# Will this change to a Trainium2 kernel pass its check?

The kernel runs 3 model parts in a row (unet, rnnt, qwen05) on the 8 cores of one Trainium2 chip. It is written with Tile and Bass and kept as a source tree under src/, which a build step joins into one file. The check builds it, runs it in the instruction-level simulator with the race detector on, and compares the outputs with a reference. The source before the change passes.

## The change

~~~diff
--- a/src/common/attend.py
+++ b/src/common/attend.py
@@ -11,7 +11,7 @@
     values: list
     bias: object
     out: object
-def run(k, s, items, p, pt, soft, mask, scores, turns, outs, at, lag, by_act=lambda n: n % 3 != 1, beside=lambda s, step, late: None):
+def run(k, s, items, p, pt, soft, mask, scores, turns, outs, at, lag, by_act=lambda n: n % 3 != 1, fill=None, beside=lambda s, step, late: None):
     nc, banks = k.nc, k.arena.banks
     total = len(items)
     scored, peaks, exps, turned, copied, inverse, mixed, done = ([None] * total for _ in range(8))
@@ -42,6 +42,8 @@
             tiles, w = len(it.values), soft[0:rows, n, :]
             if n >= 2 and turns == outs:
                 s.pe.wait(s.dve, done[n - 2])
+            for _ in range(fill[1] if fill and n == 0 else 0):
+                nc.tensor.matmul(banks(turns[1]), lhsT=k.c.ident[:], rhs=fill[0][:, 0:512], start=True, stop=True)
             s.pe.wait(s.act, exps[n])
             turned[n] = s.pe.up(turn.blocks(k, bank, [p[n % len(p)][0:rows, r * 128 : r * 128 + 128] for r in range(tiles)], rows))
             s.dve.wait(s.act, exps[n])
@@ -55,6 +57,8 @@
             ps, w = banks(outs[n % 2])[0:rows, at : at + 64], soft[0:rows, n, :]
             if n >= 2 and turns != outs:
                 s.pe.wait(s.dve, done[n - 2])
+            for _ in range(fill[2] if fill else 0):
+                nc.tensor.matmul(banks(outs[n % 2])[:, 64:512], lhsT=k.c.ident[:], rhs=fill[0][:, 0:448], start=True, stop=True)
             s.pe.wait(*copied[n])
             mixed[n] = s.pe.up(matmul.accumulate(k, ps, ((pt[n % 2][:, r * rows : r * rows + rows], v) for r, v in enumerate(it.values))))
             s.dve.wait(s.pe, mixed[n])
--- a/src/common/stream.py
+++ b/src/common/stream.py
@@ -48,6 +48,9 @@
                     self.queue.dma_start(out=load.out, in_=load.source).then_inc(sem, 16)
                 counts[sem] = counts.get(sem, 0) + 16 * len(group)
                 done[(sem, counts[sem])] = [t[:] for t in {load.tensor.name: load.tensor for load in group}.values()]
+    def pause(self):
+        with self.tc.tile_critical(done={}):
+            self.queue.wait_ge(self.gate, self.opened)
     def beside(self, loads):
         tensors = {load.tensor.name: load.tensor for load in loads}.values()
         with self.tc.tile_critical(done={(self.landed, 16 * len(loads)): [t[:] for t in tensors]}):
--- a/src/qwen05/config.py
+++ b/src/qwen05/config.py
@@ -9,7 +9,8 @@
 HID = 608
 HT = ((0, 128), (128, 128), (256, 128), (384, 128), (512, 96))
 EPS = 1e-6
-FILL = 8
+FILL = 14
+STEP_FILL = (2, 1)
 ROW, MIX, PART, LANES = 0, 1, 2, 4
 OUT = 8
 FIRST = 640
--- a/src/qwen05/fold.py
+++ b/src/qwen05/fold.py
@@ -12,6 +12,8 @@
         for i in range(2):
             for b in range(2):
                 mm = k.nc.tensor.matmul(h.x[b], lhsT=self.p.fold[:, i, :], rhs=h.parts[i][:, cols[b]], start=False, stop=True, skip_group_check=True)
+                if self.last and i == b == 0:
+                    k.stream.open(mm)
         s.pe.up(mm)
         if self.last:
             for b, (line, copy) in enumerate(((s.dve, k.nc.vector.tensor_copy), (s.act, k.nc.scalar.copy))):
--- a/src/qwen05/heads.py
+++ b/src/qwen05/heads.py
@@ -3,7 +3,7 @@
 from src.qwen05 import config as cf
 class Heads(order.Stage):
     def __init__(self, k, p, h, w, norm=None, behind=False):
-        self.k, self.p, self.h, self.layer, self.norm, self.behind = k, p, h, w.layer, norm, behind
+        self.k, self.p, self.h, self.w, self.norm, self.behind = k, p, h, w, norm, behind
     def items(self):
         p, h, out = self.p, self.h, []
         for n in range(4):
@@ -12,12 +12,12 @@
             keys = [(0, cf.HALF * f.g, f.k[rows, :]) for f in p.halves[: h.g]] + [(0, cf.HALF * h.g, h.k[rows, 0:own])]
             values = [p.halves[r // 2].v[:, r % 2, rows] for r in range(t + 1)]
             q = h.q[rows, t % 2 * 128 : t % 2 * 128 + 128]
-            out.append(attend.Item(q=q, keys=keys, shape=(1, 128 * (t + 1)), masked=True, values=values, bias=p.bv[:, self.layer, rows], out=h.mix[t % 2][:, rows]))
+            out.append(attend.Item(q=q, keys=keys, shape=(1, 128 * (t + 1)), masked=True, values=values, bias=p.bv[:, self.w.layer, rows], out=h.mix[t % 2][:, rows]))
         return out
     def uses(self):
         k, p, h = self.k, self.p, self.h
         psum, known = k.arena.over(0, 2, 4, 6), [x for f in p.halves[: h.g + 1] for x in (f.k, f.v)]
-        parts = dict(pe=[h.q, *known, p.mask, k.c.ident, *p.p, *p.pt, *psum], act=[*psum, h.soft, *p.p, *p.pt], dve=[*psum, h.soft, *p.pt, p.bv])
+        parts = dict(pe=[h.q, self.w.v, *known, p.mask, k.c.ident, *p.p, *p.pt, *psum], act=[*psum, h.soft, *p.p, *p.pt], dve=[*psum, h.soft, *p.pt, p.bv])
         for line, tensors in (self.norm.uses() if self.norm else {}).items():
             parts[line] = parts.get(line, []) + tensors
         return parts
@@ -32,8 +32,9 @@
             if (step, late) in steps:
                 norm.step(s, steps[step, late])
         scores = [k.arena.pairs[x][:, b : b + 1, :] for x in (0, 3) for b in range(2)]
+        fill = (self.w.v[:].rearrange("p t c -> p (t c)"), *cf.STEP_FILL)
         by_act = (lambda n: n % 2 == 1) if norm else (lambda n: n > 1)
-        done = attend.run(k, s, self.items(), p.p, p.pt, h.soft, p.mask[:], scores, (4, 5), (2, 0), 0, 3, by_act, beside)
+        done = attend.run(k, s, self.items(), p.p, p.pt, h.soft, p.mask[:], scores, (4, 5), (2, 0), 0, 3, by_act, fill, beside)
         for t in range(2):
             s.finished(s.dve, done[3 - 2 * t], h.mix[t])
     def send(self):
--- a/src/schedule.py
+++ b/src/schedule.py
@@ -60,6 +60,7 @@
         k.store(0, u.slots, range(6))
         qwen_norm.first(k, q, r.yrows, r)
         qwen_layer.run(k, q, w, in_qwen)
+        k.stream.pause()
         for h in q.halves:
             k.store(2, h.slots, h.tiles)
 
~~~

## Review

The diff adds pause() and a new k.stream.open(mm) call in fold.py, both tied to the stream's gate and opened count. This look, taken from the stream.py hunk, asks how gate, opened and open() are set, who waits on the gate, and on which queue the wait of pause() stands.

~~~text
$ cat -n src/common/stream.py | sed -n '1,70p'
1	from typing import NamedTuple
2	from src.common.arena import BYTES
3	RING = 3
4	PIECE = 340_000
5	class Load(NamedTuple):
6	    tensor: object
7	    out: object
8	    source: object
9	def whole(tensor, source):
10	    return Load(tensor, tensor[:], source)
11	def size(load):
12	    n = BYTES[load.tensor.dtype]
13	    for x in load.out.shape:
14	        n *= x
15	    return n
16	def pieces(load):
17	    n, count = load.out.shape[1], -(-size(load) // PIECE)
18	    step = -(-n // count)
19	    return [Load(load.tensor, load.out[:, x : min(x + step, n)], load.source[:, x : min(x + step, n)]) for x in range(0, n, step)]
20	class Stream:
21	    def __init__(self, k):
22	        self.tc, self.queue = k.tc, k.nc.sync
23	        self.ring = [k.tc.alloc_semaphore(f"load{i}") for i in range(RING)]
24	        self.gate, self.opened, self.turn = k.tc.alloc_semaphore("gate"), 0, 0
25	        self.other, self.landed = k.nc.scalar, k.tc.alloc_semaphore("load_act")
26	    def open(self, inst):
27	        inst.then_inc(self.gate, 1)
28	        self.opened += 1
29	        return self.opened
30	    def send(self, groups, gates=()):
31	        gates, parts = [*gates] + [self.opened] * (len(groups) - len(gates)), []
32	        for gate, group in zip(gates, groups):
33	            if sum(size(load) for load in group) <= PIECE:
34	                parts.append((gate, group))
35	            else:
36	                parts += [(gate, [piece]) for load in group for piece in pieces(load)]
37	        done, counts, passed = {}, {}, 0
38	        with self.tc.tile_critical(done=done):
39	            for gate, group in parts:
40	                if gate > passed:
41	                    self.queue.wait_ge(self.gate, gate)
42	                    passed = gate
43	                sem = self.ring[self.turn % RING]
44	                self.turn += 1
45	                if counts.get(sem):
46	                    self.queue.wait_ge(sem, counts[sem])
47	                for load in group:
48	                    self.queue.dma_start(out=load.out, in_=load.source).then_inc(sem, 16)
49	                counts[sem] = counts.get(sem, 0) + 16 * len(group)
50	                done[(sem, counts[sem])] = [t[:] for t in {load.tensor.name: load.tensor for load in group}.values()]
51	    def beside(self, loads):
52	        tensors = {load.tensor.name: load.tensor for load in loads}.values()
53	        with self.tc.tile_critical(done={(self.landed, 16 * len(loads)): [t[:] for t in tensors]}):
54	            for load in loads:
55	                self.other.dma_start(out=load.out, in_=load.source).then_inc(self.landed, 16)
~~~

stream.py lines 26-29 show open() adding one to gate on the instruction given and to opened, and lines 31 and 41 have send() wait for gate on nc.sync, so pause() would block nc.sync. This look, from open in those lines, asks for each caller of the stream, for gate users, and for FILL.

~~~text
$ grep -rnE 'stream\.|\.open\(|\.gate|gates|FILL|self\.last|last=|\.pause' src
src/qwen05/down.py:23:                    k.stream.open(mm)
src/qwen05/config.py:12:FILL = 8
src/qwen05/layer.py:31:        joined(k, Fold(k, p, a, last=i == 1), Up(k, p, b, w, LAST, None if i else Norm(k, p, a, 2, BANK)), Table(k, "Exp"), Down(k, b, w))
src/qwen05/layer.py:32:    joined(k, Fold(k, p, b, last=True))
src/qwen05/project.py:28:                    k.stream.open(mm)
src/qwen05/plan.py:9:        self.gate, self.up = put(f"q{i}_wg", [128, 7, cf.HID], BF16), put(f"q{i}_wu", [128, 7, cf.HID], BF16)
src/qwen05/fold.py:4:    def __init__(self, k, p, h, last=False):
src/qwen05/fold.py:5:        self.k, self.p, self.h, self.last = k, p, h, last
src/qwen05/fold.py:8:        return dict(pe=[self.p.fold, *h.parts, h.bank]) | (dict(dve=[h.bank], act=[h.bank]) if self.last else {})
src/qwen05/fold.py:16:        if self.last:
src/qwen05/fold.py:21:        if self.last:
src/qwen05/up.py:14:        parts = dict(pe=[w.gate, w.up, h.ht, *pairs], act=[*pairs, *p.sg], dve=[*pairs, *p.sg, h.hid])
src/qwen05/up.py:26:            for b, wt in enumerate((w.gate, w.up)):
src/qwen05/load.py:18:    return [[whole(t, ins[n][i].rearrange(TILES, p=128))] for t, n in ((w.gate, "w_gate"), (w.up, "w_up"))]
src/schedule.py:19:    send = k.stream.send
src/schedule.py:34:            fill.run(k, k.arena.pairs[2], r.w_in, qwen_config.FILL)
src/schedule.py:48:    with tc.manual_schedule(), k.x.open(u.shared + q.shared):
src/schedule.py:50:        k.stream.beside(unet_load.third(k, u))
src/schedule.py:54:        gates = rnnt_layer.steps(k, r, u.y, u.yrows, u.yout)
src/schedule.py:56:        send(rnnt_load.fourth(k, r) + qwen_load.projections(k, w[0], 0), [*gates, gates[-1]])
src/common/stream.py:24:        self.gate, self.opened, self.turn = k.tc.alloc_semaphore("gate"), 0, 0
src/common/stream.py:27:        inst.then_inc(self.gate, 1)
src/common/stream.py:30:    def send(self, groups, gates=()):
src/common/stream.py:31:        gates, parts = [*gates] + [self.opened] * (len(groups) - len(gates)), []
src/common/stream.py:32:        for gate, group in zip(gates, groups):
src/common/stream.py:41:                    self.queue.wait_ge(self.gate, gate)
src/common/matmul.py:6:            k.stream.open(last)
src/common/exchange.py:30:        self.last = lanes
src/common/exchange.py:34:        for lane, (count, dsts) in self.last.items():
src/common/kernel.py:13:        self.stream, self.pid = stream.Stream(self), self.nc.sync.partition_id()
src/rnnt/first.py:23:        k.stream.open(lstm.seed(k, p))
src/rnnt/config.py:12:FILL = 8
src/rnnt/lstm.py:7:def gates(k, g, n):
src/rnnt/lstm.py:15:    out = gates(k, g, n)
src/rnnt/lstm.py:61:                                opened.append(k.stream.open(last))
src/rnnt/lstm.py:69:                count, ps = len(tiles), gates(k, g, n)
src/rnnt/layer.py:22:        fill.emit(k, k.arena.banks(6), p.w_in, cf.FILL)
src/unet/config.py:9:FILL = (5, 0, 4)
src/unet/project.py:29:                    k.stream.open(mm)
src/unet/plan.py:32:        self.mix, self.last = [put(f"u_mix{t}", [128, 64], BF16) for t in range(6)], put("u_last", [96, 128], BF16)
(43 lines in all)
~~~

The result lists opens in down.py:23, project.py:28, matmul.py:6, first.py:23, lstm.py:61 and unet/project.py:29, and FILL used at schedule.py:34. This look asks in which order sends, the qwen layers, pause() and the store are emitted, and which FILL is meant there.

~~~text
$ cat -n src/schedule.py | sed -n '14,66p'
14	from src.unet import plan as unet_plan
15	def run(tc, ins, outs):
16	    k = Kernel(tc, ins, outs)
17	    u, r, q = unet_plan.Plan(k), rnnt_plan.Plan(k), qwen_plan.Plan(k)
18	    w = [qwen_plan.Weights(k, i) for i in range(2)]
19	    send = k.stream.send
20	    def in_unet(stage):
21	        if stage == "conv1":
22	            send(unet_load.second(k, u) + rnnt_load.w_in(k, r, 0, 3) + qwen_load.mixed(k, w[0], 0, 0))
23	            qwen_tables.fixed(k, q)
24	        elif stage == "norm2":
25	            qwen_tables.vectors(k, q)
26	            qwen_tables.angles(k, q)
27	            rnnt_layer.prepare(k, r)
28	        elif stage == "conv2":
29	            send(rnnt_load.w_in(k, r, 3, 5) + qwen_load.mixed(k, w[0], 0, 1))
30	        elif stage == "heads":
31	            send(unet_load.fourth(k, u) + rnnt_load.second(k, r) + rnnt_load.third(k, r))
32	    def in_qwen(i, stage):
33	        if stage == "start":
34	            fill.run(k, k.arena.pairs[2], r.w_in, qwen_config.FILL)
35	        elif i == 0 and stage == "project a":
36	            send(qwen_load.up(k, w[0], 0)[:1])
37	        elif i == 0 and stage == "project b":
38	            send(qwen_load.up(k, w[0], 0)[1:] + qwen_load.down(k, w[0], 0))
39	        elif i == 0 and stage == "up a":
40	            k.rows(1, q.out1)
41	            send(qwen_load.projections(k, w[1], 1) + qwen_load.mixed(k, w[1], 1, 0) + qwen_load.mixed(k, w[1], 1, 1))
42	        elif i == 0 and stage == "up b":
43	            send(qwen_load.up(k, w[1], 1)[:1])
44	        elif i == 1 and stage == "project a":
45	            send(qwen_load.up(k, w[1], 1)[1:])
46	        elif i == 1 and stage == "project b":
47	            send(qwen_load.down(k, w[1], 1))
48	    with tc.manual_schedule(), k.x.open(u.shared + q.shared):
49	        send(unet_load.first(k, u) + qwen_load.vectors(k, q) + rnnt_load.first(k, r))
50	        k.stream.beside(unet_load.third(k, u))
51	        k.table("Silu")
52	        unet_layer.run(k, u, in_unet, lambda: (rnnt_layer.ahead(k, r), [r.w_back, r.state0, *k.arena.over(4)]))
53	        k.table("Sigmoid")
54	        gates = rnnt_layer.steps(k, r, u.y, u.yrows, u.yout)
55	        unet_layer.send(k, u)
56	        send(rnnt_load.fourth(k, r) + qwen_load.projections(k, w[0], 0), [*gates, gates[-1]])
57	        k.table("Exp")
58	        rnnt_layer.mlp(k, r)
59	        k.x.arrive(hold=True)
60	        k.store(0, u.slots, range(6))
61	        qwen_norm.first(k, q, r.yrows, r)
62	        qwen_layer.run(k, q, w, in_qwen)
63	        for h in q.halves:
64	            k.store(2, h.slots, h.tiles)
~~~

The earlier grep shows Fold built at qwen05/layer.py:31 with last=i == 1 and at line 32 with last=True, so two Fold stages would open the gate. This look asks in which order the layer emits heads, folds and sends, and what is joined with what.

~~~text
$ cat -n src/qwen05/layer.py | sed -n '1,40p'
1	from src.common.order import Table, joined
2	from src.qwen05.down import Down
3	from src.qwen05.fold import Fold
4	from src.qwen05.heads import Heads
5	from src.qwen05.mixed import Mixed
6	from src.qwen05.norm import Norm
7	from src.qwen05.project import Project
8	from src.qwen05.up import Up
9	FIRST, LAST = slice(0, 3), slice(3, 5)
10	BANK = 2
11	def run(k, p, weights, during):
12	    a, b = p.halves
13	    during(0, "start")
14	    for i, w in enumerate(weights):
15	        if i == 0:
16	            joined(k, Project(k, p, a, w), Heads(k, p, a, w, behind=True))
17	            during(i, "project a")
18	        else:
19	            joined(k, Project(k, p, a, w))
20	            during(i, "project a")
21	            joined(k, Fold(k, p, b), Heads(k, p, a, w, Norm(k, p, b, 2, BANK)))
22	        joined(k, Project(k, p, b, w))
23	        during(i, "project b")
24	        joined(k, Mixed(k, a, w), Heads(k, p, b, w, Norm(k, p, a, 2 * i + 1, BANK)))
25	        k.table("Silu")
26	        joined(k, Up(k, p, a, w, FIRST))
27	        during(i, "up a")
28	        joined(k, Mixed(k, b, w), Up(k, p, a, w, LAST, Norm(k, p, b, 2 * i + 1, BANK)), Down(k, a, w))
29	        joined(k, Up(k, p, b, w, FIRST))
30	        during(i, "up b")
31	        joined(k, Fold(k, p, a, last=i == 1), Up(k, p, b, w, LAST, None if i else Norm(k, p, a, 2, BANK)), Table(k, "Exp"), Down(k, b, w))
32	    joined(k, Fold(k, p, b, last=True))
~~~

schedule.py:62-64 puts pause() after the last fold, and layer.py:21,24 joins Heads with a Norm given bank 2, the bank that the out fill writes for even n. This look asks how heads.py places its beside norm steps and which line emits the tiles it claims.

~~~text
$ cat -n src/qwen05/heads.py | sed -n '1,50p'
1	from src.common import attend
2	from src.common import order
3	from src.qwen05 import config as cf
4	class Heads(order.Stage):
5	    def __init__(self, k, p, h, w, norm=None, behind=False):
6	        self.k, self.p, self.h, self.layer, self.norm, self.behind = k, p, h, w.layer, norm, behind
7	    def items(self):
8	        p, h, out = self.p, self.h, []
9	        for n in range(4):
10	            j, t = n % 2, h.tiles[1 - n // 2]
11	            rows, own = slice(j * cf.HEAD, (j + 1) * cf.HEAD), 128 * (t % 2 + 1)
12	            keys = [(0, cf.HALF * f.g, f.k[rows, :]) for f in p.halves[: h.g]] + [(0, cf.HALF * h.g, h.k[rows, 0:own])]
13	            values = [p.halves[r // 2].v[:, r % 2, rows] for r in range(t + 1)]
14	            q = h.q[rows, t % 2 * 128 : t % 2 * 128 + 128]
15	            out.append(attend.Item(q=q, keys=keys, shape=(1, 128 * (t + 1)), masked=True, values=values, bias=p.bv[:, self.layer, rows], out=h.mix[t % 2][:, rows]))
16	        return out
17	    def uses(self):
18	        k, p, h = self.k, self.p, self.h
19	        psum, known = k.arena.over(0, 2, 4, 6), [x for f in p.halves[: h.g + 1] for x in (f.k, f.v)]
20	        parts = dict(pe=[h.q, *known, p.mask, k.c.ident, *p.p, *p.pt, *psum], act=[*psum, h.soft, *p.p, *p.pt], dve=[*psum, h.soft, *p.pt, p.bv])
21	        for line, tensors in (self.norm.uses() if self.norm else {}).items():
22	            parts[line] = parts.get(line, []) + tensors
23	        return parts
24	    def emit(self, s):
25	        k, p, h, norm = self.k, self.p, self.h, self.norm
26	        for line, n in h.ready if self.behind else ():
27	            s.pe.wait(line, n)
28	        steps = {(0, False): 1, (1, True): 2} if norm else {}
29	        if norm:
30	            norm.step(s, 0)
31	        def beside(s, step, late):
32	            if (step, late) in steps:
33	                norm.step(s, steps[step, late])
34	        scores = [k.arena.pairs[x][:, b : b + 1, :] for x in (0, 3) for b in range(2)]
35	        by_act = (lambda n: n % 2 == 1) if norm else (lambda n: n > 1)
36	        done = attend.run(k, s, self.items(), p.p, p.pt, h.soft, p.mask[:], scores, (4, 5), (2, 0), 0, 3, by_act, beside)
37	        for t in range(2):
38	            s.finished(s.dve, done[3 - 2 * t], h.mix[t])
39	    def send(self):
40	        k, h = self.k, self.h
41	        if self.norm:
42	            self.norm.send()
43	        k.x.scatter([(h.lane + cf.MIX, h.mixes[16 * t : 16 * t + 16, :, :], h.mix[t][:]) for t in (1, 0)], "R (S s) d -> S s R d")
~~~

layer.py:10 and 24 hand bank 2 to the Norm that runs beside Heads, and the diff fills columns 64 to 512 of outs banks 2 and 0. This look asks which columns of bank 2 the Norm writes and reads, and on which step.

~~~text
$ cat -n src/qwen05/norm.py | sed -n '1,75p'
1	from concourse import mybir
2	from src.common import order
3	from src.common import roots
4	from src.common import turn
5	from src.qwen05 import config as cf
6	ALU, ACTF = mybir.AluOpType, mybir.ActivationFunctionType
7	class Norm:
8	    def __init__(self, k, p, h, gain, bank):
9	        self.k, self.p, self.h, self.gain, self.bank = k, p, h, gain, bank
10	    def uses(self):
11	        k, h, psum = self.k, self.h, self.k.arena.over(self.bank)
12	        return dict(pe=[h.h, k.c.ident, *psum], act=[h.bank, h.sq, h.norm, h.h], dve=[h.bank, h.norm, h.h, self.p.cols, *psum], pool=[h.norm, k.c.neg_half])
13	    def step(self, s, step):
14	        v, h, n = self.k.nc.vector, self.h, self.h.norm
15	        if step == 0:
16	            s.act.wait(s.pe, s.pe.n)
17	            s.dve.wait(s.act, s.act.up(self.k.nc.scalar.activation(
18	                out=h.sq[h.span, :], in_=h.both, func=ACTF.Square, scale=cf.C**-0.5, accum_out=n[h.span, 0:1])))
19	            for b in range(2):
20	                s.dve.up(v.tensor_copy(n[h.rows[b], 1:2], n[h.rows[1 - b], 0:1]))
21	            s.dve.own()
22	            s.pool.wait(s.dve, s.dve.up(v.tensor_scalar(
23	                out=n[h.span, 2:3], in0=n[h.span, 0:1], scalar1=n[h.span, 1:2], scalar2=cf.EPS, op0=ALU.add, op1=ALU.add)))
24	            self.rooted = roots.inverse(self.k, s, n[h.span, 3:4], n[h.span, 2:3], h.span.start)
25	        elif step == 1:
26	            s.dve.wait(s.pool, self.rooted)
27	            s.act.wait(s.pool, self.rooted)
28	            scale = [n[rows, 3:4] for rows in h.rows]
29	            self.scaled = [(s.dve, s.dve.up(v.tensor_scalar_mul(h.h[:, 0 : cf.WIDE], h.x[0], scale[0])))]
30	            self.scaled.append((s.act, s.act.up(self.k.nc.scalar.activation(out=h.h[:, cf.WIDE :], in_=h.x[1], func=ACTF.Copy, scale=scale[1]))))
31	        elif step == 2:
32	            for line, count in self.scaled:
33	                s.pe.wait(line, count)
34	            ps = self.k.arena.banks(self.bank)
35	            s.dve.wait(s.pe, s.pe.up(turn.blocks(self.k, ps, [h.h[:, t * 128 : t * 128 + 128] for t in range(cf.KT)], cf.ROWS)))
36	            ps = turn.view(ps, 128, cf.KT * cf.ROWS).rearrange("p (k s) -> p k s", s=cf.ROWS)
37	            gain = self.p.gains[:, self.gain, :].unsqueeze(2).broadcast_to([128, cf.KT, cf.ROWS])
38	            s.finished(s.dve, s.dve.up(v.tensor_tensor(out=h.cols[:], in0=ps, in1=gain, op=ALU.mult)), h.cols)
39	    def send(self):
40	        send(self.k, self.h)
41	def send(k, h, hold=False):
42	    k.x.gather([(h.lane + cf.ROW, h.ht[:].rearrange("p r k s -> p r (k s)"), h.cols[:].rearrange("p k s -> p (k s)"))], "R p f -> S p R f", hold)
43	def first(k, p, rows, work):
44	    nc, v, n, twice = k.nc, k.nc.vector, work.w, slice(0, cf.C - cf.FIRST)
45	    psum = k.arena.over(2)
46	    pe = [rows, work.scaled, k.c.ident, *psum, *k.arena.over(cf.X)]
47	    with order.section(k, act=[rows, work.sq, n], pe=pe, dve=[rows, work.sq, work.scaled, n, p.cols, *psum], pool=[n, k.c.neg_half]) as s:
48	        s.act.up(nc.scalar.activation(out=work.sq[:, twice.stop :], in_=rows[:, twice.stop :], func=ACTF.Square, scale=cf.C**-0.5, accum_out=n[:, 0:1]))
49	        s.dve.up(v.scalar_tensor_tensor(out=work.sq[:, twice], in0=rows[:, twice], scalar=2.0 / cf.C, in1=rows[:, twice], op0=ALU.mult, op1=ALU.mult, accum_out=n[:, 1:2]))
50	        s.dve.wait(s.act, s.act.n)
51	        s.dve.own()
52	        s.pool.wait(s.dve, s.dve.up(v.tensor_scalar(out=n[:, 2:3], in0=n[:, 0:1], scalar1=n[:, 1:2], scalar2=cf.EPS, op0=ALU.add, op1=ALU.add)))
53	        for h in p.halves:
54	            mine = k.c.ident[0:64, 32 * h.g : 32 * h.g + 32]
55	            for b, at, part in ((0, 0, slice(0, cf.WIDE)), (1, 0, slice(cf.WIDE, cf.FIRST)), (1, cf.FIRST - cf.WIDE, twice)):
56	                out = h.x[b][:, at : at + part.stop - part.start]
57	                s.pe.up(nc.tensor.matmul(out, lhsT=mine, rhs=rows[:, part], start=at == 0, stop=True, skip_group_check=True))
58	        s.dve.wait(s.pool, roots.inverse(k, s, n[:, 3:4], n[:, 2:3]))
59	        s.pe.wait(s.dve, s.dve.up(v.tensor_scalar_mul(work.scaled[:], rows[:], n[:, 3:4])))
60	        s.dve.wait(s.pe, s.pe.up(turn.blocks(k, k.arena.banks(2), [work.scaled[:, t * 128 : t * 128 + 128] for t in range(cf.FIRST // 128)], 64)))
61	        ps = turn.view(k.arena.banks(2), 128, cf.FIRST // 2).rearrange("p (k s) -> p k s", s=64)
62	        for h in p.halves:
63	            for lo, hi in ((0, 5), (5, 7)):
64	                gain = p.gains[:, 0, lo:hi].unsqueeze(2).broadcast_to([128, hi - lo, cf.ROWS])
65	                done = s.dve.up(v.tensor_tensor(out=h.cols[:, lo:hi, :], in0=ps[:, 0 : hi - lo, 32 * h.g : 32 * h.g + 32], in1=gain, op=ALU.mult))
66	            s.finished(s.dve, done, h.cols)
67	    for h in p.halves:
68	        send(k, h, hold=h.g == 1)
69	    k.x.gather([(cf.OUT, p.out1[t][:], rows[16 * t : 16 * t + 16, :]) for t in range(4)], "R s c -> S (R s) c")
~~~

The diff puts fill matmuls into attend.run in front of the turn of n == 0 and in front of each mixed product. This look, from those hunks, asks which waits of the tensor engine stand before them and when each beside step is emitted.

~~~text
$ cat -n src/common/attend.py | sed -n '1,75p'
1	from typing import NamedTuple
2	from concourse import mybir
3	from src.common import matmul
4	from src.common import turn
5	ALU, ACTF, AX = mybir.AluOpType, mybir.ActivationFunctionType, mybir.AxisListType
6	class Item(NamedTuple):
7	    q: object
8	    keys: list
9	    shape: tuple
10	    masked: bool
11	    values: list
12	    bias: object
13	    out: object
14	def run(k, s, items, p, pt, soft, mask, scores, turns, outs, at, lag, by_act=lambda n: n % 3 != 1, beside=lambda s, step, late: None):
15	    nc, banks = k.nc, k.arena.banks
16	    total = len(items)
17	    scored, peaks, exps, turned, copied, inverse, mixed, done = ([None] * total for _ in range(8))
18	    for step in range(total + lag + 1):
19	        n = step
20	        if n < total:
21	            it, ps, rows = items[n], scores[n % len(scores)], items[n].q.shape[1]
22	            (count, width), w = it.shape, soft[0:rows, n, :]
23	            view = ps[0:rows, 0:count, 0:width]
24	            for x, (b, first, keys) in enumerate(it.keys):
25	                more = it.masked and x == len(it.keys) - 1
26	                mm = nc.tensor.matmul(ps[0:rows, b, first : first + keys.shape[1]], lhsT=it.q, rhs=keys, start=True, stop=not more)
27	            if it.masked:
28	                mm = nc.tensor.matmul(ps[:, 0, width - 128 : width], lhsT=k.c.ident[:], rhs=mask, start=False, stop=True)
29	            scored[n] = s.pe.up(mm)
30	            s.dve.wait(s.pe, scored[n])
31	            peaks[n] = s.dve.up(nc.vector.tensor_reduce(out=w[:, 0:1], in_=view, axis=AX.XY, op=ALU.max, negate=True))
32	            beside(s, step, False)
33	            s.act.wait(s.dve, peaks[n])
34	            if n >= len(p):
35	                s.act.wait(s.pe, turned[n - len(p)])
36	            out = p[n % len(p)][0:rows, 0 : width * count].rearrange("p (b c) -> p b c", c=width)
37	            exps[n] = s.act.up(nc.scalar.activation(out=out, in_=view, func=ACTF.Exp, bias=w[:, 0:1], scale=1.0, accum_out=w[:, 1:2]))
38	        beside(s, step, True)
39	        n = step - lag
40	        if 0 <= n < total:
41	            it, bank, rows = items[n], banks(turns[n % 2]), items[n].q.shape[1]
42	            tiles, w = len(it.values), soft[0:rows, n, :]
43	            if n >= 2 and turns == outs:
44	                s.pe.wait(s.dve, done[n - 2])
45	            s.pe.wait(s.act, exps[n])
46	            turned[n] = s.pe.up(turn.blocks(k, bank, [p[n % len(p)][0:rows, r * 128 : r * 128 + 128] for r in range(tiles)], rows))
47	            s.dve.wait(s.act, exps[n])
48	            inverse[n] = s.dve.up(nc.vector.reciprocal(w[:, 2:3], w[:, 1:2]))
49	            line, copy = (s.act, nc.scalar.copy) if by_act(n) else (s.dve, nc.vector.tensor_copy)
50	            line.wait(s.pe, turned[n])
51	            copied[n] = line, line.up(copy(pt[n % 2][:, 0 : tiles * rows], turn.view(bank, 128, tiles * rows)))
52	        n = step - lag - 1
53	        if n >= 0:
54	            it, rows = items[n], items[n].q.shape[1]
55	            ps, w = banks(outs[n % 2])[0:rows, at : at + 64], soft[0:rows, n, :]
56	            if n >= 2 and turns != outs:
57	                s.pe.wait(s.dve, done[n - 2])
58	            s.pe.wait(*copied[n])
59	            mixed[n] = s.pe.up(matmul.accumulate(k, ps, ((pt[n % 2][:, r * rows : r * rows + rows], v) for r, v in enumerate(it.values))))
60	            s.dve.wait(s.pe, mixed[n])
61	            s.dve.wait(s.dve, inverse[n])
62	            done[n] = s.dve.up(nc.vector.scalar_tensor_tensor(out=it.out, in0=ps, scalar=w[:, 2:3], in1=it.bias, op0=ALU.mult, op1=ALU.add))
63	    return done
~~~

attend.py:45,53-59 show PE waiting for exps before the turn and for copied before the product, and norm.py:35-38 show DVE reading a turned view of bank 2; the fill stands ahead of the copied wait. This look, from w.v in the diff, asks where w.v, later weights and h.bank are placed.

~~~text
$ cat -n src/qwen05/plan.py | sed -n '1,70p'
1	from src.common.arena import BF16, F32
2	from src.qwen05 import config as cf
3	class Weights:
4	    def __init__(self, k, i):
5	        put = k.arena.region(f"qwen weights {i}")
6	        self.layer = i
7	        self.q, self.k, self.v = (put(f"q{i}_w{n}", [128, 7, 128], BF16) for n in "qkv")
8	        self.o = put(f"q{i}_wo", [128, 7, cf.C], BF16)
9	        self.gate, self.up = put(f"q{i}_wg", [128, 7, cf.HID], BF16), put(f"q{i}_wu", [128, 7, cf.HID], BF16)
10	        self.down = put(f"q{i}_wd", [128, 5, cf.C], BF16)
11	class Half:
12	    def __init__(self, k, put, first, shared, slots, g):
13	        self.g, self.tiles, self.lane = g, (2 * g, 2 * g + 1), cf.LANES * g
14	        name = lambda n: f"q{'ab'[g]}_{n}"
15	        [self.bank], at = k.arena.over(cf.X), 2 * cf.ROWS * g
16	        self.span, self.rows = slice(at, at + 2 * cf.ROWS), [slice(at + cf.ROWS * b, at + cf.ROWS * (b + 1)) for b in range(2)]
17	        self.both, self.x = k.arena.banks(cf.X)[self.span, 0 : cf.WIDE], [k.arena.banks(cf.X)[x, 0 : cf.WIDE] for x in self.rows]
18	        self.h, self.cols = put(name("h"), [cf.ROWS, cf.C], BF16), put(name("cols"), [128, cf.KT, cf.ROWS], BF16)
19	        self.sq, self.norm = put(name("sq"), [128, cf.WIDE], BF16), put(name("norm"), [128, 4], F32)
20	        self.ht = first(name("ht"), [128, 8, cf.KT, cf.ROWS], BF16)
21	        self.raw = [put(name(f"raw{i}"), [128, cf.HALF], BF16) for i in range(2)]
22	        self.t1 = [put(name(f"t1{i}"), [128, cf.HALF], BF16) for i in range(2)]
23	        self.t2 = [put(name(f"t2{i}"), [128, cf.HALF], BF16) for i in range(2)]
24	        self.q, self.k = put(name("q"), [128, cf.HALF], BF16), put(name("k"), [128, cf.HALF], BF16)
25	        self.vt, self.v = put(name("vt"), [128, cf.HALF], BF16), put(name("v"), [128, 2, 128], BF16)
26	        self.soft = put(name("soft"), [128, 4, 4], F32)
27	        self.mix = [put(name(f"mix{t}"), [128, 128], BF16) for t in range(2)]
28	        self.mixes, self.mixt = shared(name("mixes"), [cf.ROWS, 8, 128], BF16), put(name("mixt"), [128, 7, cf.ROWS], BF16)
29	        self.hid = put(name("hid"), [128, 5, cf.HALF], BF16)
30	        self.part = [put(name(f"part{t}"), [128, cf.C], BF16) for t in range(2)]
31	        self.parts = [shared(name(f"parts{t}"), [128, cf.C], BF16) for t in range(2)]
32	        self.slots = slots(name("slots"), [cf.ROWS, 8, cf.C], BF16)
33	        self.shared = [self.ht, self.mixes, *self.parts, self.slots]
34	class Plan:
35	    def __init__(self, k):
36	        put = k.arena.region("tables")
37	        self.mask, self.perm = put("q_mask", [128, 128], BF16), put("q_perm", [128, 128], BF16)
38	        self.same, self.fold = put("q_same", [128, 16], F32), put("q_fold", [128, 2, cf.ROWS], BF16)
39	        self.cos, self.sin = put("q_cos", [128, cf.T], BF16), put("q_sin", [128, cf.T], BF16)
40	        self.bv = put("q_bv", [128, 2, 128], BF16)
41	        self.rows, self.cols = put("q_rows", [4 + 4 * cf.KT, 128], BF16), put("q_cols", [128, 4 + 4 * cf.KT], F32)
42	        self.gains = self.cols[:, 4:].rearrange("p (n t) -> p n t", t=cf.KT)
43	        put = k.arena.region("angles")
44	        self.angles = [put(f"q_angle{i}", [128, 4, 32], BF16) for i in range(2)]
45	        self.angles4 = [put(f"q_angle4{i}", [128, 4, 4, 32], BF16) for i in range(2)]
46	        places = [k.arena.region(f"qwen half {g}") for g in range(2)]
47	        put = places[1]
48	        self.p = [put(f"q_p{i}", [128, 512], BF16) for i in range(4)]
49	        self.pt = [put(f"q_pt{i}", [128, 512], BF16) for i in range(2)]
50	        self.sg = [put(f"q_sg{i}", [128, cf.HALF], F32) for i in range(2)]
51	        others = [k.arena.region(f"qwen {name}") for name in ("first", "shared", "slots")]
52	        out = k.arena.region("rnnt out")
53	        self.halves = [Half(k, place, *others, g) for g, place in enumerate(places)]
54	        self.out1 = [out(f"q_out1{t}", [128, cf.FIRST], BF16) for t in range(4)]
55	        self.shared = [*self.out1, *(t for h in self.halves for t in h.shared)]
~~~

norm.py:35-36 show turn.blocks writing bank 2 and turn.view giving a view of it, with KT times ROWS columns, without the element type. This look asks for the definitions of blocks and view, and of banks, pairs and over, with the constants KT and ROWS, so that the bytes of bank 2 can be compared.

~~~text
$ grep -rnE 'def (blocks|view|over|banks)|self\.(banks|pairs)|bitcast|^(KT|ROWS|WIDE|C) =|KT,|ROWS =|is_transpose|transpose\(' src
src/qwen05/norm.py:37:            gain = self.p.gains[:, self.gain, :].unsqueeze(2).broadcast_to([128, cf.KT, cf.ROWS])
src/qwen05/config.py:2:C = 896
src/qwen05/config.py:3:KT = 7
src/qwen05/config.py:5:ROWS = 32
src/qwen05/config.py:6:WIDE = 448
src/qwen05/tables.py:36:            ps = k.arena.banks(5 + n).bitcast(BF16)
src/qwen05/tables.py:38:                mm = nc.tensor.transpose(ps[:, i * 128 : i * 128 + 128], wide[:, i, :, :].rearrange("p b c -> p (b c)"), k.c.ident[:])
src/qwen05/project.py:23:        turned = vt.bitcast(BF16)[:, 2 * cf.HALF : 3 * cf.HALF]
src/qwen05/project.py:51:            mm = nc.tensor.transpose(turned[:, r * 128 : r * 128 + 128], h.vt[:, r * 128 : r * 128 + 128], k.c.ident[:])
src/qwen05/plan.py:18:        self.h, self.cols = put(name("h"), [cf.ROWS, cf.C], BF16), put(name("cols"), [128, cf.KT, cf.ROWS], BF16)
src/qwen05/plan.py:20:        self.ht = first(name("ht"), [128, 8, cf.KT, cf.ROWS], BF16)
src/qwen05/plan.py:41:        self.rows, self.cols = put("q_rows", [4 + 4 * cf.KT, 128], BF16), put("q_cols", [128, 4 + 4 * cf.KT], F32)
src/qwen05/load.py:32:        loads.append(Load(p.rows, p.rows[at : at + cf.KT, :], ins[name][i].rearrange("(t p) -> t p", p=128)))
src/common/turn.py:2:def blocks(k, bank, sources, width):
src/common/turn.py:3:    ps = bank.bitcast(BF16)
src/common/turn.py:6:        last = k.nc.tensor.transpose(ps[0:q, i * width : i * width + p], src, k.c.ident[0:p, 0:p])
src/common/turn.py:8:def view(bank, rows, cols):
src/common/turn.py:9:    return bank.bitcast(BF16)[0:rows, 0:cols]
src/common/arena.py:40:        self.pairs = {n // 2: self.psum[n] for n in (0, 4, 6)}
src/common/arena.py:41:    def banks(self, n):
src/common/arena.py:43:    def over(self, *banks):
src/rnnt/config.py:1:C = 640
src/rnnt/config.py:3:KT = 5
src/rnnt/config.py:6:ROWS = SEQ * STEPS
src/rnnt/project.py:12:    done = [s.pe.up(mm) for mm in matmul.wide(k, outs, p.w_o, p.trail, cf.KT, cf.HALF)]
src/unet/config.py:2:C = 640
src/unet/config.py:4:KT = 5
src/unet/config.py:10:RESID, MIX, ROWS = 10, 5, 3
src/unet/norms.py:12:def banks(pair):
src/unet/norms.py:16:    k.x.gather([(cf.KT * x + t, out[:], p.h[x][t :: cf.KT, :]) for t, out in enumerate(p.every[x])], "R p t -> S (R p) t")
~~~

turn.py:3-9 show bf16 transposes, so seven 32-wide blocks take 224 columns times 2 bytes, bytes 0 to 448 of bank 2; the fill from column 64 of 4 bytes starts at byte 256. arena.py:40 was named for pairs. This look asks whether order.py adds waits that s.pe.wait does not show.

~~~text
$ cat -n src/common/order.py | sed -n '1,80p'
1	from contextlib import contextmanager
2	class Line:
3	    def __init__(self, tc, engine, name):
4	        self.engine, self.sem, self.n = engine, tc.alloc_semaphore(name), 0
5	    def up(self, inst):
6	        inst.then_inc(self.sem, 1)
7	        self.n += 1
8	        return self.n
9	    def wait(self, other, n):
10	        if n > 0:
11	            self.engine.wait_ge(other.sem, n)
12	    def own(self):
13	        self.wait(self, self.n)
14	class Lines:
15	    def __init__(self, tc):
16	        nc = tc.nc
17	        self.pe, self.act, self.dve = Line(tc, nc.tensor, "pe"), Line(tc, nc.scalar, "act"), Line(tc, nc.vector, "dve")
18	        self.pool = Line(tc, nc.gpsimd, "pool")
19	        self.early = []
20	    def finished(self, line, n, *tensors):
21	        self.early.append((line, n, tensors))
22	@contextmanager
23	def section(k, **uses):
24	    done, lines = {}, k.lines
25	    lines.early = []
26	    for name in uses:
27	        getattr(lines, name).n = 0
28	    with k.tc.tile_critical(done=done):
29	        yield lines
30	        for line, n, tensors in [(getattr(lines, e), getattr(lines, e).n, t) for e, t in uses.items()] + lines.early:
31	            done.setdefault((line.sem, n), []).extend(t[:] for t in tensors)
32	def joined(k, *stages):
33	    uses = {}
34	    for stage in stages:
35	        for line, tensors in stage.uses().items():
36	            uses[line] = uses.get(line, []) + tensors
37	    with section(k, **uses) as s:
38	        for stage in stages:
39	            stage.emit(s)
40	    for stage in stages:
41	        stage.send()
42	class Stage:
43	    def __init__(self, k):
44	        self.k = k
45	    def uses(self):
46	        return {}
47	    def send(self):
48	        pass
49	class Table(Stage):
50	    def __init__(self, k, func):
51	        self.k, self.func = k, func
52	    def emit(self, s):
53	        self.k.table(self.func)
~~~

plan.py:5-10 put w.v in the region "qwen weights" of its layer and plan.py:15 puts h.bank in cf.X. This look, from arena.py:40-43 and region, asks who else lies in the bytes of w.v and which banks over(0, 2, 4, 6) names.

~~~text
$ cat -n src/common/arena.py | sed -n '1,75p'
1	from concourse import mybir
2	F32, BF16 = mybir.dt.float32, mybir.dt.bfloat16
3	BYTES = {F32: 4, BF16: 2}
4	BANK = 512
5	KB = 1024
6	SIZE = 207 * KB + 512
7	REGIONS = {
8	    "consts": (0, 1.75),
9	    "tables": (1.75, 12.5),
10	    "unet weights": (12.5, 27.5),
11	    "rnnt rows": (12.5, 15.25),
12	    "qwen first": (15.25, 22.5),
13	    "rnnt weights": (27.5, 109),
14	    "unet gathers": (54, 62),
15	    "unet convs": (62, 68.5),
16	    "qwen weights 1": (27.5, 70.5),
17	    "qwen half 0": (70.75, 97.75),
18	    "qwen shared": (97.75, 109),
19	    "qwen half 1": (109, 141.5),
20	    "unet work": (109, 145.5),
21	    "rnnt work": (109, 141.5),
22	    "rnnt vectors": (145.5, 151.5),
23	    "rnnt state": (165.5, 166.25),
24	    "rnnt out": (22.5, 27.5),
25	    "unet slots": (151.75, 161.75),
26	    "qwen weights 0": (162, 205),
27	    "zeros": (162, 164),
28	    "unet more": (164, 165.5),
29	    "angles": (205, 207.5),
30	    "unet out": (205, 206.25),
31	    "qwen slots": (162, 190),
32	}
33	class Arena:
34	    def __init__(self, tc):
35	        self.nc = tc.nc
36	        self.slab = self.nc.alloc_sbuf_tensor("arena", [128, SIZE], mybir.dt.uint8)
37	        self.base = self.nc.sbuf_base - SIZE
38	        sizes = {0: 2, 2: 1, 3: 1, 4: 2, 6: 2}
39	        self.psum = {n: self.nc.alloc_psum_tensor(f"banks{n}", [128, count, BANK], F32) for n, count in sizes.items()}
40	        self.pairs = {n // 2: self.psum[n] for n in (0, 4, 6)}
41	    def banks(self, n):
42	        return self.psum[n][:, 0, :] if n in self.psum else self.psum[n - 1][:, 1, :]
43	    def over(self, *banks):
44	        return [t for n, t in self.psum.items() if not banks or {n, n + t.shape[1] - 1} & set(banks)]
45	    def region(self, name):
46	        return Region(self, *(int(kb * KB) for kb in REGIONS[name]))
47	class Region:
48	    def __init__(self, arena, at, end):
49	        self.arena, self.at, self.end = arena, at, end
50	    def __call__(self, name, shape, dtype):
51	        size = BYTES[dtype]
52	        for n in shape[1:]:
53	            size *= n
54	        at, self.at = self.at, self.at + -(-size // 32) * 32
55	        assert at % 32 == 0 and self.at <= self.end, (name, self.at / KB, self.end / KB)
56	        return self.arena.nc.alloc_sbuf_tensor_at(name, list(shape), dtype, offset=self.arena.base + at)
~~~

stream.py:53 passes a filled done to tile_critical and stream.py:38 one that line 50 fills inside the block, while pause() passes one that stays empty. This look asks where the libraries define tile_critical and how they handle done, so that an empty mapping can be judged for a refusal by the build.

~~~text
$ grep -rnE 'def tile_critical|tile_critical\(|done( is|:| or|\.items|=| not)|if (not )?done' lib/concourse
(library or docs, not printed)
~~~

The grep did not show how an empty done is handled beyond tile_rust.pyi:849-854 allowing a mapping or None, so a refusal of pause() stays open. arena.py:16-26 shows no live half or shared region in the bytes of weights 1, and order.py:9-11 adds no hidden wait. Does the check confirm that the out fill for item 0 races with the Norm read of bank 2?

## Verdict

1. The change adds idle matmuls to attend.run, opens the gate in the last folds and makes nc.sync wait for it before the final stores.
2. Bank 2 weighs most. With a Norm (layer.py:21,24), norm.py:35-38 transposes into bank 2 at step (1, True), then DVE reads it: 7 times 32 bf16 columns, bytes 0 to 448 (turn.py:3-9). The fill for item 0 writes fp32 columns 64 to 512, from byte 256. Bytes 256 to 448 are shared.
3. Before, the product of item 0 stood behind s.pe.wait(*copied[0]) (attend.py:58). With a Norm, heads.py:35 gives copied[0] to DVE, which makes that copy after the Norm read.
4. Now the fill stands ahead of that wait. PE has waited for exps[0] and exps[1]; exps[1] needs peaks[1], which DVE makes before the Norm read. exps[2] comes later. order.py:9-11 adds nothing, so nothing orders the write after the read.
5. Bank 0 fills follow exps[0], the last read of score 0, on PE. Columns 0 to 64 are untouched.
6. w.v: arena.py:16-26 gives weights 1 no overlap with the Qwen halves; "qwen slots" overlaps weights 0, its arrival time unread. Open.
7. Bank 5 fill beside Project (layer.py:16): Project's banks unread. Open.
8. Gate: PE increments in program order; the empty done is unread. Open, likely harmless.

Forecast: data race.

## The check

~~~text
tile_stack_unet_rnnt_qwen05.py: 47 modules, 1544 lines
E   concourse.bass_interp.WorkerRaceCondition: Worker process crashed during simulation: 1 (exit code 1), 2 (exit code 1), 3 (exit code 1), 4 (exit code 1), 6 (exit code 1)
E   Worker 1 raised bass_rust.PsumBankConflict: PSUM bank conflict (core 0): PE WRITE(banks2) and the earlier DVE READ(banks2) both use PSUM bank 2, partitions 0-31, and nothing orders them: the earlier instruction is DVE instruction #192 and engine PE is only synchronized with DVE instructions through #191. Two engines may not access one 2048-byte PSUM bank within the same 32-partition quadrant at the same time, reads included and whether or not their bytes overlap (here partitions 0-127 on DVE and 0-127 on PE): the bank is one single-ported RAM per partition and the hardware does not arbitrate. On trn2 the NEFF runs to completion and NRT reports TRAINIUM_NC_ERROR_TYPE_PSUM_COLLISION (NRT_EXEC_COMPLETED_WITH_ERR, code 1004), a colliding read can return corrupted data and a colliding Activation or DVE write is mostly dropped; measured for every pairing of a PE write, an Activation read or write and a DVE read or write in one block, clean across quadrants and across banks. Order the two with a semaphore wait, or put them on different banks. (neuron-cc's scheduler fences such pairs, in
E   Prior Instruction I-2448 : DVE TensorTensor wait:S[collective_0_88]>=112 out=[dt.bfloat16@timed_kernel/qa_cols_225_set:[[224, 128], [1, 224]]] in=[dt.bfloat16@banks2_set:[[1024, 128], [1, 224]], dt.float32@timed_kernel/q_cols_211_set+11:[[32, 128], [1, 7], [0, 32]]] op=AluOpType.mult  update:S[dve]++1 layer=timed_kernel
E   Current Instruction I-2483 :  PE Matmult out=[dt.float32@banks2_set+64:[[512, 128], [1, 448]]] in=[dt.bfloat16@timed_kernel/q0_wv_282_set:[[896, 128], [1, 448]], dt.bfloat16@timed_kernel/ident_95_set:[[128, 128], [1, 128]]] start_tensor_calc=True stop_tensor_calc=True tile_size=(128, 128) tile_position=(0, 0)  layer=timed_kernel
E   Prior READ AP: PhysicalAccessPattern(ap=[[1024, 128], [1, 224]], offset=0, dtype=dt.bfloat16, dynamic_ap_info=None, memref='banks2', memsetref='banks2_set', shape_register=None, bass_ap=None)
E   Current WRITE AP: PhysicalAccessPattern(ap=[[512, 128], [1, 448]], offset=64, dtype=dt.float32, dynamic_ap_info=None, memref='banks2', memsetref='banks2_set', shape_register=None, bass_ap=None)
E   Prior Instruction Traceback:
E     File "test_sim_stack_unet_rnnt_qwen05.py", line 1161, in test_tile_stack_unet_rnnt_qwen05
E       _rtest()
E     File "test_sim_stack_unet_rnnt_qwen05.py", line 867, in test_tile_stack_unet_rnnt_qwen05
E       _ret = tile_stack_unet_rnnt_qwen05_kernel(tc, ins, outs)
E     File "src/main.py:6, in tile_stack_unet_rnnt_qwen05_kernel
E       schedule__run(tc, ins, outs)
E     File "src/schedule.py:62, in schedule__run
E       qwen05_layer__run(k, q, w, in_qwen)
E     File "src/qwen05/layer.py:24, in qwen05_layer__run
E       common_order__joined(k, qwen05_mixed__Mixed(k, a, w), qwen05_heads__Heads(k, p, b, w, qwen05_norm__Norm(k, p, a, 2 * i + 1, qwen05_layer__BANK)))
E     File "src/common/order.py:39, in common_order__joined
E       stage.emit(s)
E     File "src/qwen05/heads.py:37, in emit
E       done = common_attend__run(k, s, self.items(), p.p, p.pt, h.soft, p.mask[:], scores, (4, 5), (2, 0), 0, 3, by_act, fill, beside)
E     File "src/common/attend.py:38, in common_attend__run
E       beside(s, step, True)
E     File "src/qwen05/heads.py:33, in beside
E       norm.step(s, steps[step, late])
E     File "src/qwen05/norm.py:38, in step
E       s.finished(s.dve, s.dve.up(v.tensor_tensor(out=h.cols[:], in0=ps, in1=gain, op=qwen05_norm__ALU.mult)), h.cols)
E   Current Instruction Traceback:
E     File "test_sim_stack_unet_rnnt_qwen05.py", line 1161, in test_tile_stack_unet_rnnt_qwen05
E       _rtest()
E     File "test_sim_stack_unet_rnnt_qwen05.py", line 867, in test_tile_stack_unet_rnnt_qwen05
E       _ret = tile_stack_unet_rnnt_qwen05_kernel(tc, ins, outs)
E     File "src/main.py:6, in tile_stack_unet_rnnt_qwen05_kernel
E       schedule__run(tc, ins, outs)
E     File "src/schedule.py:62, in schedule__run
E       qwen05_layer__run(k, q, w, in_qwen)
E     File "src/qwen05/layer.py:24, in qwen05_layer__run
E       common_order__joined(k, qwen05_mixed__Mixed(k, a, w), qwen05_heads__Heads(k, p, b, w, qwen05_norm__Norm(k, p, a, 2 * i + 1, qwen05_layer__BANK)))
E     File "src/common/order.py:39, in common_order__joined
E       stage.emit(s)
...
E       done = common_attend__run(k, s, self.items(), p.p, p.pt, h.soft, p.mask[:], scores, (4, 5), (2, 0), 0, 3, by_act, fill, beside)
E     File "src/common/attend.py:61, in common_attend__run
E       nc.tensor.matmul(banks(outs[n % 2])[:, 64:512], lhsT=k.c.ident[:], rhs=fill[0][:, 0:448], start=True, stop=True)
E   (The other workers' errors are in this exception's `raised`, and on stderr.)
1 failed
~~~

## Finding the cause

The run confirms the race: instruction I-2483, a PE matmul at attend.py:61, writes bank 2 while PE is synchronized with DVE only through instruction 191, and the DVE read of norm.py:38 is instruction 192. This look asks which conflicts the other workers raised, in the printed errors of check.log, and whether any names another bank, engine or tensor.

~~~text
$ grep -rnE 'raised |conflict \(core|RaceCondition|Deadlock|deadlock|uninitialized' check.log
349:E   concourse.bass_interp.WorkerRaceCondition: Worker process crashed during simulation: 1 (exit code 1), 2 (exit code 1), 3 (exit code 1), 4 (exit code 1), 6 (exit code 1)
350:E   Worker 1 raised bass_rust.PsumBankConflict: PSUM bank conflict (core 0): PE WRITE(banks2) and the earlier DVE READ(banks2) both use PSUM bank 2, partitions 0-31, and nothing orders them: the earlier instruction is DVE instruction #192 and engine PE is only synchronized with DVE instructions through #191. Two en
~~~

The output puts the Norm read at DVE instruction 192 and the last DVE instruction known to PE at 191. This look at the changed attend.py asks which recorded DVE count, already made when PE reaches line 60, comes after that Norm read and before copied[0].

~~~text
$ cat -n src/common/attend.py | sed -n '28,67p'
28	                mm = nc.tensor.matmul(ps[:, 0, width - 128 : width], lhsT=k.c.ident[:], rhs=mask, start=False, stop=True)
29	            scored[n] = s.pe.up(mm)
30	            s.dve.wait(s.pe, scored[n])
31	            peaks[n] = s.dve.up(nc.vector.tensor_reduce(out=w[:, 0:1], in_=view, axis=AX.XY, op=ALU.max, negate=True))
32	            beside(s, step, False)
33	            s.act.wait(s.dve, peaks[n])
34	            if n >= len(p):
35	                s.act.wait(s.pe, turned[n - len(p)])
36	            out = p[n % len(p)][0:rows, 0 : width * count].rearrange("p (b c) -> p b c", c=width)
37	            exps[n] = s.act.up(nc.scalar.activation(out=out, in_=view, func=ACTF.Exp, bias=w[:, 0:1], scale=1.0, accum_out=w[:, 1:2]))
38	        beside(s, step, True)
39	        n = step - lag
40	        if 0 <= n < total:
41	            it, bank, rows = items[n], banks(turns[n % 2]), items[n].q.shape[1]
42	            tiles, w = len(it.values), soft[0:rows, n, :]
43	            if n >= 2 and turns == outs:
44	                s.pe.wait(s.dve, done[n - 2])
45	            for _ in range(fill[1] if fill and n == 0 else 0):
46	                nc.tensor.matmul(banks(turns[1]), lhsT=k.c.ident[:], rhs=fill[0][:, 0:512], start=True, stop=True)
47	            s.pe.wait(s.act, exps[n])
48	            turned[n] = s.pe.up(turn.blocks(k, bank, [p[n % len(p)][0:rows, r * 128 : r * 128 + 128] for r in range(tiles)], rows))
49	            s.dve.wait(s.act, exps[n])
50	            inverse[n] = s.dve.up(nc.vector.reciprocal(w[:, 2:3], w[:, 1:2]))
51	            line, copy = (s.act, nc.scalar.copy) if by_act(n) else (s.dve, nc.vector.tensor_copy)
52	            line.wait(s.pe, turned[n])
53	            copied[n] = line, line.up(copy(pt[n % 2][:, 0 : tiles * rows], turn.view(bank, 128, tiles * rows)))
54	        n = step - lag - 1
55	        if n >= 0:
56	            it, rows = items[n], items[n].q.shape[1]
57	            ps, w = banks(outs[n % 2])[0:rows, at : at + 64], soft[0:rows, n, :]
58	            if n >= 2 and turns != outs:
59	                s.pe.wait(s.dve, done[n - 2])
60	            for _ in range(fill[2] if fill else 0):
61	                nc.tensor.matmul(banks(outs[n % 2])[:, 64:512], lhsT=k.c.ident[:], rhs=fill[0][:, 0:448], start=True, stop=True)
62	            s.pe.wait(*copied[n])
63	            mixed[n] = s.pe.up(matmul.accumulate(k, ps, ((pt[n % 2][:, r * rows : r * rows + rows], v) for r, v in enumerate(it.values))))
64	            s.dve.wait(s.pe, mixed[n])
65	            s.dve.wait(s.dve, inverse[n])
66	            done[n] = s.dve.up(nc.vector.scalar_tensor_tensor(out=it.out, in0=ps, scalar=w[:, 2:3], in1=it.bias, op0=ALU.mult, op1=ALU.add))
67	    return done
~~~

attend.py:31 shows peaks[2] as the first DVE count emitted after the late step of step 1 that holds the Norm read, while line 60 still stands ahead of line 62. The grep of check.log shows the bank 2 conflict of core 0 alone; workers 2, 3, 4 and 6 are listed as crashed. Does a PE wait for peaks[2] before the first out fill remove it?

The message names a PE write and an earlier DVE read of bank 2 on core 0. The Norm beside Heads (layer.py:24) transposes into bank 2 at step 1 and its tensor_tensor, norm.py:38, reads it as DVE instruction 192. PE then waits for exps[0] and exps[1] only in the turns at attend.py:47; exps[1] follows peaks[1], which DVE makes before the Norm read, so PE is synchronized through 191. At step 4 the added lines 60-61 write bank 2 for item 0 ahead of the copied[0] wait at line 62, the wait that used to cover the read, because heads.py gives that copy to DVE. The added fill loop set it off. A wait for peaks[2], emitted on DVE after the Norm read, restores the order and leaves the fill ahead of copied[0].

~~~diff
--- a/src/common/attend.py
+++ b/src/common/attend.py
@@ -57,6 +57,8 @@
             ps, w = banks(outs[n % 2])[0:rows, at : at + 64], soft[0:rows, n, :]
             if n >= 2 and turns != outs:
                 s.pe.wait(s.dve, done[n - 2])
+            if fill and n == 0:
+                s.pe.wait(s.dve, peaks[2])
             for _ in range(fill[2] if fill else 0):
                 nc.tensor.matmul(banks(outs[n % 2])[:, 64:512], lhsT=k.c.ident[:], rhs=fill[0][:, 0:448], start=True, stop=True)
             s.pe.wait(*copied[n])
~~~

The bank 2 conflict at attend.py:61 should disappear, because PE then knows of DVE past the Norm read. The kernel likely passes; the arrival of the slots over weights 0 and the gate wait of pause() were not read to the end and remain the likeliest sources of another failure.

~~~text
tile_stack_unet_rnnt_qwen05.py: 47 modules, 1546 lines
Relative error of output 0 in the simulator: 2.671e-03
Relative error of output 1 in the simulator: 3.643e-03
Relative error of output 2 in the simulator: 4.241e-03
1 passed
~~~

## Why

In src/common/attend.py the added loop at lines 60-61 has PE write columns 64 to 512 of bank 2 for item 0 ahead of the wait for copied[0] at line 62. Beside Heads with a Norm, the DVE tensor_tensor at src/qwen05/norm.py:38 reads bank 2 at step 1, after peaks[1] and before peaks[2]. PE had waited for exps[1], which follows peaks[1]; the run raised PsumBankConflict, with DVE instruction 192 against synchronization through 191. Adding only a PE wait for peaks[2] before that fill made the check pass, which isolates the missing order.

In these versions, the first out write to bank 2 beside a Norm held where PE had first waited for a DVE count later than the Norm read, copied[0] or peaks[2], and failed where it had not.

Read before the verdict: src/common/stream.py:1-70, src/schedule.py:14-66, src/qwen05/layer.py:1-40, src/qwen05/heads.py:1-50, src/qwen05/norm.py:1-75, src/common/attend.py:1-75, src/qwen05/plan.py:1-70, src/common/order.py:1-80, src/common/arena.py:1-75.
